# Will this change to a Trainium2 kernel pass its check?

The kernel runs 3 model parts in a row (beit, dsv2, gptneo) on the 8 cores of one Trainium2 chip. It is written with Tile and Bass and kept as a source tree under src/, which a build step joins into one file. The check builds it, runs it in the instruction-level simulator with the race detector on, and compares the outputs with a reference. The source before the change passes.

## The change

~~~diff
--- a/src/beit/finish.py
+++ b/src/beit/finish.py
@@ -8,7 +8,7 @@
 def parts(t):
     return t.y0p0, t.y0p1, t.y0p2, t.y0p3
 def piece(nc, arena, c, t, s, p):
-    ls, g = first_column("beit_ls_m"), first_column("dsv2_g_a")
+    ls = first_column("beit_ls_m")
     y, part, ks = arena.bank(SUM[p], 128), (t.yall0, t.yall1, t.yall2, t.yall3)[p], slice(2 * p, 2 * p + 2)
     own = parts(t)[p]
     accumulate(nc, y, ((c.eye[:], part[:, r, :, :]) for r in range(8))).then_inc(s.pe, 1)
@@ -17,14 +17,10 @@
         last = nc.vector.scalar_tensor_tensor(own[:, k % 2, :], y[:, (k % 2) * 64:(k % 2 + 1) * 64], c.cols_a[:, ls + k:ls + k + 1],
                                               t.x1bT[:, k, :], ALU.mult, ALU.add)
     last.then_inc(s.dve, 1)
-    nc.vector.wait_ge(s.dve, 3 * p + 1)
+    nc.vector.wait_ge(s.dve, 2 * p + 1)
     nc.vector.tensor_tensor(t.sq[:, ks, :], own[:], own[:], ALU.mult).then_inc(s.dve, 1)
-    for half in range(2):
-        gains = c.cols_b[:, g + 8 * half + 2 * p:g + 8 * half + 2 * p + 2].unsqueeze(2).broadcast_to([128, 2, 64])
-        nc.vector.tensor_tensor(t.y0g[:, half, ks, :], own[:], gains, ALU.mult)
-    nc.vector.tensor_copy(t.y0T[:, :, ks, :], own[:].unsqueeze(1).broadcast_to([128, 2, 2, 64])).then_inc(s.dve, 1)
 def squares(nc, arena, c, t, s, p):
-    nc.tensor.wait_ge(s.dve, 3 * p + 2)
+    nc.tensor.wait_ge(s.dve, 2 * p + 2)
     for k in (2 * p, 2 * p + 1):
         row = nc.tensor.matmul(arena.bank(6, 64), c.ones[:], t.sq[:, k, :], start=k == 0, stop=k == 7)
         col = nc.tensor.matmul(arena.bank(7, 1, rows=64), t.sq[:, k, :], c.ones[:, 0:1], start=k == 0, stop=k == 7)
@@ -33,18 +29,16 @@
     for p in range(4):
         piece(nc, arena, c, t, s, p)
         if p:
+            latents.project(nc, arena, parts(t)[p - 1], d, s, p - 1)
             squares(nc, arena, c, t, s, p - 1)
-        if p in (1, 2):
-            latents.project(nc, arena, t, d, s, p - 1)
+    for last in latents.project(nc, arena, parts(t)[3], d, s, 3):
+        last.then_inc(s.pe, 1)
     squares(nc, arena, c, t, s, 3).then_inc(s.pe, 1)
-    latents.project(nc, arena, t, d, s, 2)
-    for last in latents.project(nc, arena, t, d, s, 3):
-        last.then_inc(s.pe, 1)
-    nc.scalar.wait_ge(s.pe, 5)
+    nc.scalar.wait_ge(s.pe, 7)
     inv_root(nc, s, 0, t.rinv[:], arena.bank(6, 64), c.eps6[:], 1.0 / 1024)
     r = d.small[0:64, 0:1]
     inv_root(nc, s, 2, r, arena.bank(7, 1, rows=64), c.eps6[0:64, :], 1.0 / 1024)
-    return 7, 4, 12, 0
+    return 7, 4, 8, 0
 def rows(nc, arena, c, t, pieces, s):
     for i, bank in enumerate(ROWS):
         tp = arena.bank16(bank)
--- a/src/beit/plan.py
+++ b/src/beit/plan.py
@@ -37,7 +37,6 @@
     "beit.ysrc2": ("down", 12288, [128, 8, 2, 64], BF16),
     "beit.ysrc3": ("down", 14336, [128, 8, 2, 64], BF16),
     "beit.hid": ("down", 24576, [128, 4, 512], BF16),
-    "beit.y0T": ("act", 11264, [128, 2, 8, 64], BF16),
     "beit.y0p0": ("act", 8192, [128, 2, 64], BF16),
     "beit.y0p1": ("act", 8448, [128, 2, 64], BF16),
     "beit.y0p2": ("act", 8704, [128, 2, 64], BF16),
@@ -47,7 +46,6 @@
     "beit.yrow2": ("raw", 27648, [128, 1024], BF16),
     "beit.yrow3": ("const", 7296, [128, 1024], BF16),
     "beit.sq": ("act", 6656, [128, 8, 64], BF16),
-    "beit.y0g": ("act", 4096, [128, 2, 8, 64], BF16),
     "beit.rinv": ("act", 7680, [128, 64], F32),
     "beit.stats": ("act", 13312, [128, 4, 2, 6], F32),
     "beit.aggr": ("act", 13504, [128, 4, 2], F32),
--- a/src/beit/stages.py
+++ b/src/beit/stages.py
@@ -16,11 +16,14 @@
         at = k.load(done, "beit.x0", "beit.lsr")
         pid = nc.sync.partition_id()
         at = stream.rows(nc, k.s, done, (*loads.own_rows(t, k.ins, pid), *dsv2_loads.own_rows(d, k.ins, pid)), [t.xown, d.kcs], at)
-        k.load(done, "dsv2.wqr", "dsv2.wg0", at)
+        at = k.load(done, "dsv2.wqr", "dsv2.wqr", at)
+        at = stream.rows(nc, k.s, done, dsv2_loads.own_tiles(d, k.ins, pid), [d.gown, d.wkvo], at)
+        k.load(done, "beit.wo", "dsv2.lift", at)
     consts.build(nc, k.c)
-    with k.tc.tile_critical(name="pid", done={(k.s.pool, 1): []}):
-        k.pid = nc.gpsimd.partition_id()
+    with k.tc.tile_critical(name="pid", done={(k.s.pool, 1): [], (k.s.dve, 1): []}):
+        k.pid, k.on_dve = nc.gpsimd.partition_id(), nc.vector.partition_id()
         nc.gpsimd.nop().then_inc(k.s.pool, 1)
+        nc.vector.nop().then_inc(k.s.dve, 1)
 def vectors(k):
     arena, c, s, t, done = k.arena, k.c, k.s, k.b, {}
     with k.tc.tile_critical(name="beit_vec", done=done):
@@ -41,15 +44,16 @@
                              t.gb, c.eye, c.flip, c.ones, c.first, c.rows_a, c.rows_b, c.eps6, *arena.banks])
 def feed_forward(k):
     nc, tc, arena, c, s, t = k.nc, k.tc, k.arena, k.c, k.s, k.b
-    land = [t.mixr, t.hall0, t.hall1, t.yall0, t.yall1, t.yall2, t.yall3, *dsv2.landing(k), k.d.rall]
-    with tc.collective(replica_groups=EVERY, shared_outs=[x[:] for x in land], sems=12) as cc:
+    land = [t.mixr, t.hall0, t.hall1, t.yall0, t.yall1, t.yall2, t.yall3, k.d.hT, k.d.rall, k.d.wkv]
+    with tc.collective(replica_groups=EVERY, shared_outs=[x[:] for x in land], sems=13) as cc:
         scatter(cc, 0, t.mixr[:], t.mixT[:], "R p (S c) -> S p R c")
-        dsv2.fold_query(k)
+        dsv2.fold(k)
+        gather(cc, 12, k.d.wkv[:], k.d.wkvs[:])
         vectors(k)
         done = {}
         with tc.tile_critical(name="beit_out", done=done):
             nc.sync.wait_ge(s.pe, 1)
-            k.load(done, "dsv2.wkvr2", "dsv2.lift")
+            k.load(done, "beit.wdn", "dsv2.wg0")
             warm(nc, arena, c, 4, 8)
             at = out_proj.project(nc, arena, c, t, s)
             warm(nc, arena, c, 4, 8)
@@ -65,7 +69,7 @@
         done = {}
         with tc.tile_critical(name="beit_mlp", done=done):
             nc.sync.wait_ge(s.pe, 1)
-            k.load(done, "beit.wdn", "dsv2.wo")
+            k.load(done, "dsv2.wo", "dsv2.wg2")
             warm(nc, arena, c, 6, 12)
             at = mlp.up(nc, arena, c, t, s)
             done[(s.pe, at[0])] = [t.wup[:], t.hall0[:], t.hall1[:]]
@@ -85,15 +89,15 @@
     with tc.tile_critical(name="beit_end", done=done):
         nc.scalar.preload_act_table_set("natural_log_exp_and_others")
         at = finish.run(nc, arena, c, t, k.d, s)
-        done.update({(s.dve, 3 * p + 1): [y[:]] for p, y in enumerate(finish.parts(t))})
+        done.update({(s.dve, 2 * p + 1): [y[:]] for p, y in enumerate(finish.parts(t))})
         done[(s.act, 2)] = [t.rinv[:]]
-        settle(done, s, at, [t.yall0, t.yall1, t.yall2, t.yall3, t.y0g, t.y0T, t.x1bT, t.sq, k.d.wkvr, k.d.small,
-                             c.eye, c.ones, c.cols_a, c.cols_b, c.eps6, *arena.banks])
+        settle(done, s, at, [t.yall0, t.yall1, t.yall2, t.yall3, t.x1bT, t.sq, k.d.wkv, k.d.small,
+                             c.eye, c.ones, c.cols_a, c.eps6, *arena.banks])
 def rows(k):
     arena, t, s, done, pieces = k.arena, k.b, k.s, {}, dsv2.landing(k)
     with k.tc.tile_critical(name="beit_rows", done=done):
         at = finish.rows(k.nc, arena, k.c, t, pieces, s)
-        settle(done, s, at, [*pieces, *finish.row_tiles(t), k.c.eye, *[arena.banks[i] for i in finish.ROWS]])
+        settle(done, s, at, [k.d.hT, *finish.row_tiles(t), k.c.eye, *[arena.banks[i] for i in finish.ROWS]])
 def output(k):
     for i, rows in enumerate(finish.row_tiles(k.b)):
         k.out(k.outs[0][i * 128:(i + 1) * 128, :], rows[:])
--- a/src/common/order.py
+++ b/src/common/order.py
@@ -1,11 +1,10 @@
 ORDER = (
     "beit.x0", "beit.x1", "beit.x2", "beit.x3", "beit.wq", "beit.wk", "beit.wv", "beit.hank0", "beit.hank1", "beit.bor", "beit.lsr",
     "dsv2.wqr", "beit.wo", "beit.wup",
-    "dsv2.cos", "dsv2.sin", "dsv2.grow",
-    "dsv2.wkvr0", "dsv2.wkvr1", "dsv2.wg0",
-    "dsv2.wkvr2", "dsv2.wkvr3", "dsv2.lift",
-    "beit.wdn", "dsv2.wo",
-    "gptneo.k0", "gptneo.k1", "dsv2.wu0",
+    "dsv2.cos", "dsv2.sin", "dsv2.grow", "dsv2.lift",
+    "beit.wdn", "dsv2.wg0",
+    "dsv2.wo", "dsv2.wg2",
+    "gptneo.k0", "gptneo.k1", "dsv2.wu0", "dsv2.wu2",
     "dsv2.wg1", "dsv2.wu1", "dsv2.sg1", "dsv2.su1", "dsv2.wd0", "dsv2.wd1", "dsv2.wd2", "dsv2.wd3",
     "gptneo.wq", "gptneo.wk", "gptneo.wv", "gptneo.v0", "gptneo.v1", "gptneo.wo",
 )
--- a/src/dsv2/attention.py
+++ b/src/dsv2/attention.py
@@ -1,11 +1,14 @@
+import concourse.bass as bass
 from concourse import mybir
 from src.common.consts import first_column
 from src.common.softmax import attend
 ALU = mybir.AluOpType
-def scale_residual(nc, c, t, s):
+def residual(nc, c, t, s, pid):
     g = first_column("dsv2_g_m")
+    nc.vector.tensor_copy(t.resid[:].unsqueeze(1), t.hT[:, bass.ds(pid % 4, 1), 2:8, :, :]).then_inc(s.dve, 1)
+    nc.vector.wait_ge(s.dve, 1)
     for m in range(2):
-        nc.vector.tensor_scalar(t.residg[:, m, :].rearrange("p (r c) -> p r c", r=6), t.resid[:, 2:8, m, :],
+        nc.vector.tensor_scalar(t.residg[:, m, :].rearrange("p (r c) -> p r c", r=6), t.resid[:, :, m, :],
                                 c.cols_b[:, g + m:g + m + 1], None, ALU.mult)
 def run(nc, arena, c, t, s, at):
     def scores(tiles):
--- a/src/dsv2/config.py
+++ b/src/dsv2/config.py
@@ -1,5 +1,5 @@
 SCALE = 0.093819419
 HID_TILES = [128] * 6 + [112]
-SPLIT = 384
+SPLIT = 256, 384
 HALVES = slice(0, 192), slice(192, 384)
 
--- a/src/dsv2/experts.py
+++ b/src/dsv2/experts.py
@@ -7,7 +7,7 @@
 ACT = mybir.ActivationFunctionType
 def half(nc, arena, t, s, w, name, bank, j, m, tokens=slice(0, 384)):
     n = HID_TILES[j]
-    for part in {0: (f"w{name}0",), 3: (f"w{name}1",), 5: (f"s{name}1",)}.get(j, ()) if m == 0 else ():
+    for part in {0: (f"w{name}0",), 2: (f"w{name}2",), 3: (f"w{name}1",), 5: (f"s{name}1",)}.get(j, ()) if m == 0 else ():
         load = NUMBER["dsv2." + part]
         nc.tensor.wait_ge(s.ring[load % RING], 16 * (load // RING + 1))
     for r in range(8):
--- a/src/dsv2/latents.py
+++ b/src/dsv2/latents.py
@@ -1,21 +1,14 @@
 from concourse import mybir
 from src.common.consts import first_column
 from src.common.norms import inv_root
-from src.common.order import NUMBER
-from src.common.sems import RING
 ALU = mybir.AluOpType
 ACT = mybir.ActivationFunctionType
-def project(nc, arena, b, t, s, p):
-    for part in (p // 2 * 2, p // 2 * 2 + 1) if p % 2 == 0 else ():
-        load = NUMBER[f"dsv2.wkvr{part}"]
-        nc.tensor.wait_ge(s.ring[load % RING], 16 * (load // RING + 1))
-    nc.tensor.wait_ge(s.dve, 3 * p + 3)
+def project(nc, arena, y0, t, s, p):
+    nc.tensor.wait_ge(s.dve, 2 * p + 1)
     last = []
     for out, cols in ((arena.bank(0, rows=64), slice(0, 512)), (arena.bank(3, 64, rows=64), slice(512, 576))):
         for k in (2 * p, 2 * p + 1):
-            for half in range(2):
-                mm = nc.tensor.matmul(out, b.y0g[:, half, k, :], t.wkvr[:, 8 * half + k, cols],
-                                      start=k == 0 and half == 0, stop=k == 7 and half == 1)
+            mm = nc.tensor.matmul(out, y0[:, k % 2, :], t.wkv[:, k, cols], start=k == 0, stop=k == 7)
         last.append(mm)
     return last
 def norm(nc, arena, c, t, s):
--- a/src/dsv2/lift.py
+++ b/src/dsv2/lift.py
@@ -1,9 +1,9 @@
 from src.common.order import NUMBER
 from src.common.pe import accumulate, empty
 from src.common.sems import RING
-from src.dsv2.attention import scale_residual
-def run(nc, arena, c, t, s):
-    scale_residual(nc, c, t, s)
+from src.dsv2.attention import residual
+def run(nc, arena, c, t, s, pid):
+    residual(nc, c, t, s, pid)
     nc.vector.tensor_copy(t.latv[:].rearrange("p k (r c) -> p k r c", r=6),
                           t.lat[:, 2:8, 0:4, :].rearrange("p r k c -> p k r c")).then_inc(s.dve, 1)
     load = NUMBER["dsv2.lift"]
@@ -13,7 +13,7 @@
         accumulate(nc, out, ((t.lift[:, k, h * 256:h * 256 + 128], t.lat[:, 2:8, k, :]) for k in range(4))).then_inc(s.pe, 1)
         nc.scalar.wait_ge(s.pe, h + 1)
         empty(nc, s, True, t.kn[:, h, :], out)
-    nc.tensor.wait_ge(s.dve, 1)
+    nc.tensor.wait_ge(s.dve, 2)
     for j in range(3):
         out = arena.bank((5, 6, 3)[j], 256)
         if j == 2:
@@ -22,5 +22,5 @@
         accumulate(nc, out, ((t.latv[:, k, j * 128:(j + 1) * 128], v[:, k, :, :]) for k in range(4))).then_inc(s.pe, 1)
         nc.vector.wait_ge(s.pe, 3 + j)
         empty(nc, s, False, t.v[:, j, :], out)
-    return 5, 2, 4, 0
+    return 5, 2, 5, 0
 
--- a/src/dsv2/loads.py
+++ b/src/dsv2/loads.py
@@ -6,13 +6,10 @@
     out = {"dsv2.wqr": (t.wqr[:], tiles(ins["dsv2_w_q"][:, :]), t.wqr),
            "dsv2.lift": (t.lift[:], tiles(ins["dsv2_w_lift"][:, :]), t.lift),
            "dsv2.wo": (t.wo[:], tiles(ins["dsv2_w_o"][:, :]), t.wo)}
-    for n, first in enumerate((0, 8, 4, 12)):
-        k = slice(first, first + 4)
-        out[f"dsv2.wkvr{n}"] = (t.wkvr[:, k, :], tiles(ins["dsv2_w_kv"][:, :])[:, k, :], t.wkvr)
     for w, name, a, b in ((t.wg, "g", "dsv2_w_gate", "dsv2_w_sg"), (t.wu, "u", "dsv2_w_up", "dsv2_w_su")):
         expert = tiles(ins[a][0, :, :])
-        out[f"dsv2.w{name}0"] = (w[:, :, 0:SPLIT], expert[:, :, 0:SPLIT], w)
-        out[f"dsv2.w{name}1"] = (w[:, :, SPLIT:704], expert[:, :, SPLIT:704], w)
+        for part, cols in (("0", slice(0, SPLIT[0])), ("2", slice(*SPLIT)), ("1", slice(SPLIT[1], 704))):
+            out[f"dsv2.w{name}{part}"] = (w[:, :, cols], expert[:, :, cols], w)
         out[f"dsv2.s{name}1"] = (w[:, :, 704:880], tiles(ins[b][:, :]), w)
     down, shared = ins["dsv2_w_down"], ins["dsv2_w_sd"]
     out["dsv2.wd0"] = (t.wd[:, 0:5, :], tiles(down[0, 0:640, :]), t.wd)
@@ -27,4 +24,9 @@
     own = bass.ds((pid * 64 + 256) % 384, 64)
     for q, name in ((0, "cos"), (3, "sin")):
         yield t.kcs[:, q * 32:(q + 1) * 32], ins["dsv2_" + name][own, :]
+def own_tiles(t, ins, pid):
+    for n in range(2):
+        rows = bass.ds(pid * 128 + 1024 * n, 128)
+        yield t.gown[:, n:n + 1], ins["dsv2_g_a"][rows].unsqueeze(1)
+        yield t.wkvo[:, n, :], ins["dsv2_w_kv"][rows, :]
 
--- a/src/dsv2/out_proj.py
+++ b/src/dsv2/out_proj.py
@@ -26,7 +26,7 @@
         for tokens in parts:
             cores = slice(tokens.start // 64, tokens.stop // 64)
             last = nc.vector.tensor_tensor(t.x2T[:, m, tokens].rearrange("p (r c) -> p r c", c=64),
-                                           where(m, tokens).rearrange("p (r c) -> p r c", c=64), t.resid[:, 2:8, m, :][:, cores, :], ALU.add)
+                                           where(m, tokens).rearrange("p (r c) -> p r c", c=64), t.resid[:, cores, m, :], ALU.add)
         last.then_inc(s.dve, 1)
         nc.vector.wait_ge(s.dve, dve + 1)
         nc.vector.tensor_tensor(t.sq[:, m, :], t.x2T[:, m, :], t.x2T[:, m, :], ALU.mult).then_inc(s.dve, 1)
--- a/src/dsv2/plan.py
+++ b/src/dsv2/plan.py
@@ -1,7 +1,9 @@
 from src.common.arena import BF16, F32
 TABLE = {
     "dsv2.wqr": ("raw", 0, [128, 16, 384], BF16),
-    "dsv2.wkvr": ("raw", 12288, [128, 16, 576], BF16),
+    "dsv2.wkv": ("raw", 12288, [128, 8, 576], BF16),
+    "dsv2.wkvo": ("raw", 21504, [128, 2, 576], BF16),
+    "dsv2.wkvs": ("raw", 23808, [128, 576], BF16),
     "dsv2.wqc": ("attn", 0, [128, 8, 512], BF16),
     "dsv2.lift": ("attn", 17408, [128, 4, 512], BF16),
     "dsv2.wo": ("attn", 21504, [128, 16, 256], BF16),
@@ -9,6 +11,9 @@
     "dsv2.wu": ("up", 0, [128, 16, 880], BF16),
     "dsv2.wd": ("down", 0, [128, 7, 2048], BF16),
     "dsv2.diag": ("act", 2048, [128, 16, 128], BF16),
+    "dsv2.down": ("act", 6144, [128, 2, 128], BF16),
+    "dsv2.gown": ("const", 9984, [128, 2], BF16),
+    "dsv2.gownf": ("const", 10016, [128, 2], F32),
     "dsv2.qtab": ("const", 3200, [128, 384], F32),
     "dsv2.cs": ("const", 4736, [128, 3, 128], BF16),
     "dsv2.kcs": ("const", 5504, [64, 128], BF16),
@@ -20,16 +25,13 @@
     "dsv2.krot": ("const", 8960, [64, 2, 64], BF16),
     "dsv2.ktmp": ("const", 9216, [64, 2, 64], F32),
     "dsv2.small": ("const", 9728, [128, 64], F32),
-    "dsv2.hT0": ("attn", 8192, [128, 8, 2, 64], BF16),
-    "dsv2.hT1": ("attn", 10240, [128, 8, 2, 64], BF16),
-    "dsv2.hT2": ("attn", 12288, [128, 8, 2, 64], BF16),
-    "dsv2.hT3": ("attn", 14336, [128, 8, 2, 64], BF16),
+    "dsv2.hT": ("attn", 8192, [128, 4, 8, 2, 64], BF16),
     "dsv2.rall": ("act", 0, [1, 8, 64], F32),
     "dsv2.rq": ("act", 2048, [128, 384], F32),
     "dsv2.lat": ("early", 8192, [128, 8, 5, 64], BF16),
     "dsv2.mix0": ("early", 13312, [128, 8, 384], BF16),
     "dsv2.mix1": ("early", 19456, [128, 8, 384], BF16),
-    "dsv2.resid": ("early", 25600, [128, 8, 2, 64], BF16),
+    "dsv2.resid": ("early", 25600, [128, 6, 2, 64], BF16),
     "dsv2.qn": ("early", 27648, [128, 2, 384], BF16),
     "dsv2.qr": ("early", 29184, [128, 2, 384], BF16),
     "dsv2.kn": ("early", 30720, [128, 2, 384], BF16),
--- a/src/dsv2/query.py
+++ b/src/dsv2/query.py
@@ -3,7 +3,7 @@
 ALU = mybir.AluOpType
 BANKS = (4, 1, 2, 7)
 def piece(nc, arena, t, p, outputs=range(4)):
-    h = (t.hT0, t.hT1, t.hT2, t.hT3)[p]
+    h = t.hT[:, p, :, :, :]
     for n in outputs:
         for k in range(2):
             mm = nc.tensor.matmul(arena.bank(BANKS[n], 384), t.wqc[:, 2 * p + k, n * 128:(n + 1) * 128], h[:, 2:8, k, :],
--- a/src/dsv2/stages.py
+++ b/src/dsv2/stages.py
@@ -7,18 +7,15 @@
 from src.common.warm import warm
 from src.dsv2 import attention as mix
 from src.dsv2.config import HALVES
-from src.dsv2.start import landing
 from src.dsv2 import down as out_sums, experts as hidden, finish as total, latents, lift, out_proj, query
 from src.gptneo import stages as gptneo
 def attention(k):
-    nc, tc, arena, c, s, t, b = k.nc, k.tc, k.arena, k.c, k.s, k.d, k.b
-    hT = landing(k)
-    with tc.collective(replica_groups=EVERY, shared_outs=[x[:] for x in (t.resid, t.lat, t.mix0, t.mix1)], sems=4) as cc:
-        scatter(cc, 2, beit.flat(t.resid), b.y0T[:].rearrange("p d (s k) c -> p (d s) (k c)", k=2))
+    nc, tc, arena, c, s, t = k.nc, k.tc, k.arena, k.c, k.s, k.d
+    with tc.collective(replica_groups=EVERY, shared_outs=[x[:] for x in (t.lat, t.mix0, t.mix1)], sems=3) as cc:
         done = {}
         with tc.tile_critical(name="dsv2_entry", done=done):
             nc.sync.wait_ge(s.pe, 3)
-            k.load(done, "gptneo.k0", "dsv2.wu0")
+            k.load(done, "gptneo.k0", "dsv2.wu2")
             at = latents.norm(nc, arena, c, t, s)
             query.piece(nc, arena, t, 0)
             query.piece(nc, arena, t, 1)
@@ -28,16 +25,16 @@
             at = query.roots(nc, arena, c, t, s, at)
             done[(s.dve, at[2])] = [arena.banks[3][:]]
             at = query.last_piece(nc, arena, t, s, at)
-            settle(done, s, at, [t.wqc, t.latn, t.ktmp, t.krot, t.kcs, t.small, *hT, t.rall, t.rq, t.qn, t.qr, t.qtab,
+            settle(done, s, at, [t.wqc, t.latn, t.ktmp, t.krot, t.kcs, t.small, t.hT, t.rall, t.rq, t.qn, t.qr, t.qtab,
                                  c.eye, c.ones32, c.cols_b, c.eps6, *[arena.banks[i] for i in (1, 2, 4, 7)]])
-        gather(cc, 3, beit.flat(t.lat), t.lsrc[:].rearrange("p k c -> p (k c)"))
+        gather(cc, 2, beit.flat(t.lat), t.lsrc[:].rearrange("p k c -> p (k c)"))
         beit.rows(k)
         done = {}
         with tc.tile_critical(name="dsv2_mix", done=done):
-            at = lift.run(nc, arena, c, t, s)
+            at = lift.run(nc, arena, c, t, s, k.on_dve)
             at, first = mix.run(nc, arena, c, t, s, at)
             done[(s.act, first)] = [t.mixs0[:]]
-            settle(done, s, at, [t.lat, t.latv, t.lift, t.kn, t.v, t.qn, t.qr, t.p, t.pt, t.small, t.mixs1, t.resid, t.residg,
+            settle(done, s, at, [t.lat, t.latv, t.lift, t.kn, t.v, t.qn, t.qr, t.p, t.pt, t.small, t.mixs1, t.hT, t.resid, t.residg,
                                  c.eye, c.mask, c.cols_b, *arena.banks])
         for h, (dst, src) in enumerate(((t.mix0, t.mixs0), (t.mix1, t.mixs1))):
             gather(cc, h, dst[:], src[:])
--- a/src/dsv2/start.py
+++ b/src/dsv2/start.py
@@ -1,7 +1,11 @@
 from src.common.sems import settle
 from src.dsv2 import config, weights
-def fold_query(k):
+def fold(k):
     s, t, done = k.s, k.d, {}
+    with k.tc.tile_critical(name="dsv2_fold", done=done):
+        at = weights.fold_own(k.nc, k.arena, k.c, t, s, (0, 0, 0, 0))
+        settle(done, s, at, [t.gown, t.gownf, t.down, t.wkvo, t.wkvs, k.c.eye, k.arena.banks[3], k.arena.banks[7]])
+    done = {}
     with k.tc.tile_critical(name="dsv2_fold_q", done=done):
         at = weights.fold_query(k.nc, k.arena, k.c, t, s)
         settle(done, s, at, [t.diag, t.wqr, t.wqc, k.c.eye, k.c.cols_b, *[k.arena.banks[i] for i in (0, 1, 2, 6)]])
@@ -11,5 +15,5 @@
         at = weights.tables(k.nc, k.arena, k.c, t, s, config.SCALE)
         settle(done, s, at, [t.cs, t.cst, t.kcs, t.grow, t.gates, t.qtab, k.c.eye, k.c.ones, k.arena.banks[1], k.arena.banks[7]])
 def landing(k):
-    return k.d.hT0, k.d.hT1, k.d.hT2, k.d.hT3
+    return [k.d.hT[:, p, :, :, :] for p in range(4)]
 
--- a/src/dsv2/weights.py
+++ b/src/dsv2/weights.py
@@ -1,7 +1,7 @@
 from concourse import mybir
 from src.common.consts import first_column
 from src.common.order import NUMBER
-from src.common.pe import empty, turn
+from src.common.pe import accumulate, empty, turn
 from src.common.sems import RING
 ALU = mybir.AluOpType
 def diagonals(nc, c, t, s):
@@ -30,6 +30,24 @@
     nc.vector.tensor_copy(w[:, :, :, 192:224], w[:, :, :, 160:192])
     nc.vector.tensor_copy(w[:, :, :, 224:256], w[:, :, :, 128:160]).then_inc(s.dve, 1)
     return 8, 4, 13, 0
+def fold_own(nc, arena, c, t, s, at):
+    pe, act, dve, pool = at
+    nc.vector.wait_ge(s.rows, 128)
+    nc.vector.tensor_copy(t.gownf[:], t.gown[:]).then_inc(s.dve, 1)
+    nc.vector.wait_ge(s.dve, dve + 1)
+    for n in range(2):
+        last = nc.vector.tensor_scalar(t.down[:, n, :], c.eye[:], t.gownf[:, n:n + 1], None, ALU.mult)
+    last.then_inc(s.dve, 1)
+    nc.tensor.wait_ge(s.rows, 128)
+    nc.tensor.wait_ge(s.dve, dve + 2)
+    for bank, cols in ((7, slice(0, 512)), (3, slice(512, 576))):
+        out = arena.bank(bank, cols.stop - cols.start)
+        accumulate(nc, out, ((t.down[:, n, :], t.wkvo[:, n, cols]) for n in range(2))).then_inc(s.pe, 1)
+    nc.scalar.wait_ge(s.pe, pe + 1)
+    empty(nc, s, True, t.wkvs[:, 0:512], arena.bank(7))
+    nc.vector.wait_ge(s.pe, pe + 2)
+    empty(nc, s, False, t.wkvs[:, 512:576], arena.bank(3, 64))
+    return pe + 2, act + 1, dve + 3, pool
 def tables(nc, arena, c, t, s, scale):
     for name, engine in (("grow", nc.tensor), ("cos", nc.vector), ("sin", nc.vector)):
         load = NUMBER["dsv2." + name]
~~~

## Review

The change replaces the separate dsv2.wkvr loads by a folded, gathered dsv2.wkv, drops the scatter of y0T, and moves loads between stages. The first question is where each stage of src/beit/stages.py places its collectives, loads and waits before the change.

~~~text
$ cat -n src/beit/stages.py | sed -n '1,80p'
1	from src.beit import attention as mix
2	from src.beit import finish, loads, mlp, norm_in, out_proj, qkv
3	from src.common import consts, stream
4	from src.common.exchange import EVERY, gather, scatter
5	from src.common.sems import settle
6	from src.common.warm import warm
7	from src.dsv2 import loads as dsv2_loads
8	from src.dsv2 import start as dsv2
9	def flat(x):
10	    return x[:].rearrange("p r k c -> p r (k c)")
11	def start(k):
12	    nc, t, d = k.nc, k.b, k.d
13	    nc.scalar.preload_act_table_set("natural_log_exp_and_others")
14	    done = {}
15	    with k.tc.tile_critical(name="loads_in", done=done):
16	        at = k.load(done, "beit.x0", "beit.lsr")
17	        pid = nc.sync.partition_id()
18	        at = stream.rows(nc, k.s, done, (*loads.own_rows(t, k.ins, pid), *dsv2_loads.own_rows(d, k.ins, pid)), [t.xown, d.kcs], at)
19	        k.load(done, "dsv2.wqr", "dsv2.wg0", at)
20	    consts.build(nc, k.c)
21	    with k.tc.tile_critical(name="pid", done={(k.s.pool, 1): []}):
22	        k.pid = nc.gpsimd.partition_id()
23	        nc.gpsimd.nop().then_inc(k.s.pool, 1)
24	def vectors(k):
25	    arena, c, s, t, done = k.arena, k.c, k.s, k.b, {}
26	    with k.tc.tile_critical(name="beit_vec", done=done):
27	        at = out_proj.vectors(k.nc, arena, c, t, s)
28	        settle(done, s, at, [t.lsa, t.lsr, t.bls, c.cols_a, c.ones, arena.banks[3]])
29	def attention(k):
30	    nc, tc, arena, c, s, t = k.nc, k.tc, k.arena, k.c, k.s, k.b
31	    done = {}
32	    with tc.tile_critical(name="beit_in", done=done):
33	        warm(nc, arena, c, 5, 12)
34	        consts.load_first(nc, c, s, k.ins)
35	        consts.load_columns(nc, c, s, k.ins)
36	        at = norm_in.run(nc, arena, c, t, s)
37	        done.update({(s.dve, at[2] + 1): [c.cols_a[:]], (s.dve, at[2] + 3): [c.cols_b[:]]})
38	        at = qkv.run(nc, arena, c, t, s, at)
39	        at = mix.run(nc, arena, c, t, s, at)
40	        settle(done, s, at, [t.x, t.h, t.hT, t.stats, t.aggr, t.small, t.wq, t.wk, t.wv, t.qT, t.kT, t.v, t.p, t.pt, t.mixT, t.hank,
41	                             t.gb, c.eye, c.flip, c.ones, c.first, c.rows_a, c.rows_b, c.eps6, *arena.banks])
42	def feed_forward(k):
43	    nc, tc, arena, c, s, t = k.nc, k.tc, k.arena, k.c, k.s, k.b
44	    land = [t.mixr, t.hall0, t.hall1, t.yall0, t.yall1, t.yall2, t.yall3, *dsv2.landing(k), k.d.rall]
45	    with tc.collective(replica_groups=EVERY, shared_outs=[x[:] for x in land], sems=12) as cc:
46	        scatter(cc, 0, t.mixr[:], t.mixT[:], "R p (S c) -> S p R c")
47	        dsv2.fold_query(k)
48	        vectors(k)
49	        done = {}
50	        with tc.tile_critical(name="beit_out", done=done):
51	            nc.sync.wait_ge(s.pe, 1)
52	            k.load(done, "dsv2.wkvr2", "dsv2.lift")
53	            warm(nc, arena, c, 4, 8)
54	            at = out_proj.project(nc, arena, c, t, s)
55	            warm(nc, arena, c, 4, 8)
56	            at = out_proj.norm(nc, arena, c, t, s, at)
57	            done[(s.act, at[1])] = [t.hs0[:]]
58	            done[(s.dve, at[2])] = [t.hs1[:]]
59	            at = out_proj.turn_residual(nc, arena, c, t, s, at)
60	            settle(done, s, at, [t.mixr, t.wo, t.lsa, t.xown, t.bor, t.x1, t.stats, t.aggr, t.small, t.hn, t.x1bT, t.bls, c.eye, c.eye32, c.halves, c.ones,
61	                                 c.cols_a, c.eps6, *[arena.banks[i] for i in (0, 2, 3, 4, 5, 7)]])
62	        for p in range(2):
63	            gather(cc, 1 + p, flat((t.hall0, t.hall1)[p]), (t.hs0, t.hs1)[p][:].rearrange("p k c -> p (k c)"))
64	        dsv2.tables(k)
65	        done = {}
66	        with tc.tile_critical(name="beit_mlp", done=done):
67	            nc.sync.wait_ge(s.pe, 1)
68	            k.load(done, "beit.wdn", "dsv2.wo")
69	            warm(nc, arena, c, 6, 12)
70	            at = mlp.up(nc, arena, c, t, s)
71	            done[(s.pe, at[0])] = [t.wup[:], t.hall0[:], t.hall1[:]]
72	            at = mlp.down(nc, arena, t, s, at)
73	            for p, y in enumerate((t.ysrc0, t.ysrc1, t.ysrc2, t.ysrc3)):
74	                done.setdefault((s.act, at[1] - 6 + 2 * p), []).append(y[:])
75	            settle(done, s, at, [t.wdn, t.hid, c.cols_a, c.ones, c.eye, *arena.banks])
76	        for p in range(4):
77	            scatter(cc, 3 + p, flat((t.yall0, t.yall1, t.yall2, t.yall3)[p]), flat((t.ysrc0, t.ysrc1, t.ysrc2, t.ysrc3)[p]))
78	        last_sums(k)
79	        for p, (dst, src) in enumerate(zip(dsv2.landing(k), finish.parts(t))):
80	            gather(cc, 7 + p, flat(dst), src[:].rearrange("p k c -> p (k c)"))
~~~

The lines show gathers 7 to 10 landing in the hT pieces and loads issued in beit_out and beit_mlp. The four added own_tiles transfers share s.rows with the older ones: who waits on s.rows, and for which counts?

~~~text
$ grep -rnE 's\.rows|own_rows|stream\.|\.sp\b|on_dve|\.pid\b|partition_id' src
src/schedule.py:24:        return stream.issue(self.nc, self.s, self.loads, done, first, last, at)
src/common/stream.py:10:        nc.sync.nop().then_inc(s.sp, 1)
src/common/stream.py:11:        done[(s.sp, at + i + 1)] = [tensor[:]]
src/common/stream.py:15:        nc.sync.dma_start(dst, src).then_inc(s.rows, 16)
src/common/stream.py:16:    nc.sync.nop().then_inc(s.sp, 1)
src/common/stream.py:17:    done[(s.sp, at + 1)] = [x[:] for x in tensors]
src/common/sems.py:4:        self.pe, self.act, self.dve, self.pool, self.sp = (tc.alloc_semaphore(n) for n in ("pe", "act", "dve", "pool", "sp"))
src/beit/stages.py:17:        pid = nc.sync.partition_id()
src/beit/stages.py:18:        at = stream.rows(nc, k.s, done, (*loads.own_rows(t, k.ins, pid), *dsv2_loads.own_rows(d, k.ins, pid)), [t.xown, d.kcs], at)
src/beit/stages.py:22:        k.pid = nc.gpsimd.partition_id()
src/beit/out_proj.py:33:    nc.vector.wait_ge(s.rows, 64)
src/beit/loads.py:18:def own_rows(t, ins, pid):
src/dsv2/stages.py:83:        at = out_sums.last_tokens(nc, arena, t, s, k.pid)
src/dsv2/weights.py:43:    nc.vector.wait_ge(s.rows, 64)
src/dsv2/loads.py:26:def own_rows(t, ins, pid):
~~~

The grep over src/ listed the two waits on s.rows, both on nc.vector for 64 (src/beit/out_proj.py:33, src/dsv2/weights.py:43), while the change adds four transfers. This look asks how many row transfers src/beit/loads.py issues and which tiles they write.

~~~text
$ cat -n src/beit/loads.py | sed -n '1,60p'
1	import concourse.bass as bass
2	from src.beit import config
3	def tiles(ap):
4	    return ap.rearrange("(k p) n -> p k n", p=128)
5	def windows(ins, h):
6	    row = ins["beit_pos_bias"][h:h + 1, 0:config.HANKEL]
7	    return bass.AP(tensor=row.tensor, offset=row.offset, ap=[[1, 128], [1, config.HANKEL]])
8	def loads(t, ins):
9	    out = {f"beit.x{i}": (t.x[:, i, :], ins["beit_x"][i * 128:(i + 1) * 128, :], t.x) for i in range(4)}
10	    out |= {f"beit.hank{h}": (t.hank[:, h, :], windows(ins, h), t.hank) for h in range(2)}
11	    for name, w, key in (("wq", t.wq, "w_q"), ("wk", t.wk, "w_k"), ("wv", t.wv, "w_v")):
12	        out["beit." + name] = (w[:], ins["beit_" + key][:, :].rearrange("(p k) n -> p k n", k=8), w)
13	    for name, w, key in (("wo", t.wo, "w_o"), ("wup", t.wup, "w_up"), ("wdn", t.wdn, "w_down")):
14	        out["beit." + name] = (w[:], tiles(ins["beit_" + key][:, :]), w)
15	    for name, row, key in (("bor", t.bor, "b_o"), ("lsr", t.lsr, "ls_a")):
16	        out["beit." + name] = (row[:], ins["beit_" + key][:].unsqueeze(0), row)
17	    return out
18	def own_rows(t, ins, pid):
19	    x = ins["beit_x"][bass.ds(pid * 64, 64), :]
20	    for n in range(2):
21	        yield t.xown[64 * n:64 * n + 64, :], x[:, 512 * n:512 * n + 512]
~~~

The diff adds, drops or reshapes tiles in the act, raw, attn, early and const regions. This look asks which offsets and sizes src/dsv2/plan.py gives to the neighbours of the new tiles.

~~~text
$ cat -n src/dsv2/plan.py | sed -n '1,70p'
1	from src.common.arena import BF16, F32
2	TABLE = {
3	    "dsv2.wqr": ("raw", 0, [128, 16, 384], BF16),
4	    "dsv2.wkvr": ("raw", 12288, [128, 16, 576], BF16),
5	    "dsv2.wqc": ("attn", 0, [128, 8, 512], BF16),
6	    "dsv2.lift": ("attn", 17408, [128, 4, 512], BF16),
7	    "dsv2.wo": ("attn", 21504, [128, 16, 256], BF16),
8	    "dsv2.wg": ("gate", 0, [128, 16, 880], BF16),
9	    "dsv2.wu": ("up", 0, [128, 16, 880], BF16),
10	    "dsv2.wd": ("down", 0, [128, 7, 2048], BF16),
11	    "dsv2.diag": ("act", 2048, [128, 16, 128], BF16),
12	    "dsv2.qtab": ("const", 3200, [128, 384], F32),
13	    "dsv2.cs": ("const", 4736, [128, 3, 128], BF16),
14	    "dsv2.kcs": ("const", 5504, [64, 128], BF16),
15	    "dsv2.cst": ("const", 7936, [128, 2, 96], BF16),
16	    "dsv2.grow": ("const", 8960, [1, 384], BF16),
17	    "dsv2.gates": ("const", 5760, [128, 2, 384], BF16),
18	    "dsv2.lsrc": ("const", 7296, [128, 5, 64], BF16),
19	    "dsv2.latn": ("const", 7936, [64, 512], BF16),
20	    "dsv2.krot": ("const", 8960, [64, 2, 64], BF16),
21	    "dsv2.ktmp": ("const", 9216, [64, 2, 64], F32),
22	    "dsv2.small": ("const", 9728, [128, 64], F32),
23	    "dsv2.hT0": ("attn", 8192, [128, 8, 2, 64], BF16),
24	    "dsv2.hT1": ("attn", 10240, [128, 8, 2, 64], BF16),
25	    "dsv2.hT2": ("attn", 12288, [128, 8, 2, 64], BF16),
26	    "dsv2.hT3": ("attn", 14336, [128, 8, 2, 64], BF16),
27	    "dsv2.rall": ("act", 0, [1, 8, 64], F32),
28	    "dsv2.rq": ("act", 2048, [128, 384], F32),
29	    "dsv2.lat": ("early", 8192, [128, 8, 5, 64], BF16),
30	    "dsv2.mix0": ("early", 13312, [128, 8, 384], BF16),
31	    "dsv2.mix1": ("early", 19456, [128, 8, 384], BF16),
32	    "dsv2.resid": ("early", 25600, [128, 8, 2, 64], BF16),
33	    "dsv2.qn": ("early", 27648, [128, 2, 384], BF16),
34	    "dsv2.qr": ("early", 29184, [128, 2, 384], BF16),
35	    "dsv2.kn": ("early", 30720, [128, 2, 384], BF16),
36	    "dsv2.v": ("early", 32256, [128, 3, 256], BF16),
37	    "dsv2.pt": ("early", 33792, [128, 2, 3, 384], BF16),
38	    "dsv2.p": ("early", 38400, [128, 3, 384], BF16),
39	    "dsv2.latv": ("act", 2048, [128, 4, 384], BF16),
40	    "dsv2.mixs0": ("act", 5120, [128, 384], BF16),
41	    "dsv2.mixs1": ("act", 5888, [128, 384], BF16),
42	    "dsv2.x2T": ("raw", 24576, [128, 2, 384], F32),
43	    "dsv2.residg": ("act", 6656, [128, 2, 384], BF16),
44	    "dsv2.xgs0": ("early", 35328, [128, 192], BF16),
45	    "dsv2.xgs1": ("early", 35712, [128, 192], BF16),
46	    "dsv2.xgs2": ("early", 36096, [128, 384], BF16),
47	    "dsv2.sq": ("early", 36864, [128, 2, 384], BF16),
48	    "dsv2.ssrow": ("early", 38400, [1, 384], F32),
49	    "dsv2.x2n": ("act", 5376, [128, 3, 256], F32),
50	    "dsv2.xg0": ("early", 0, [128, 8, 384], BF16),
51	    "dsv2.xg1": ("early", 6144, [128, 8, 384], BF16),
52	    "dsv2.ssall": ("early", 40960, [8, 384], F32),
53	    "dsv2.rst": ("early", 27648, [128, 384], F32),
54	    "dsv2.rstg": ("early", 29184, [128, 2, 384], F32),
55	    "dsv2.t1": ("early", 32256, [128, 2, 384], F32),
56	    "dsv2.t2": ("early", 35328, [128, 2, 384], F32),
57	    "dsv2.sil": ("early", 38400, [128, 2, 384], BF16),
58	    "dsv2.hid": ("act", 0, [128, 7, 384], BF16),
59	    "dsv2.ysrc0": ("early", 13312, [128, 2048], BF16),
60	    "dsv2.ysrc1": ("early", 17408, [128, 2048], BF16),
61	    "dsv2.ysrc2": ("early", 21504, [128, 2048], BF16),
62	    "dsv2.yall0": ("gate", 0, [128, 8, 256], BF16),
63	    "dsv2.yall1": ("gate", 4096, [128, 8, 256], BF16),
64	    "dsv2.y16all": ("gate", 12288, [128, 8, 256], BF16),
65	    "dsv2.y1all0": ("up", 0, [128, 8, 256], BF16),
66	    "dsv2.y1all1": ("up", 4096, [128, 8, 256], BF16),
67	    "dsv2.y1all2": ("up", 8192, [128, 8, 256], BF16),
68	    "dsv2.four": ("up", 12288, [128, 4, 256], F32),
69	    "dsv2.y16s": ("gate", 22016, [128, 16, 16], BF16),
70	    "dsv2.y1n0": ("gate", 25088, [128, 256], BF16),
~~~

The diff places new tiles beside those of the first layer. This look asks which offsets src/beit/plan.py gives in the raw, act, attn and const regions.

~~~text
$ cat -n src/beit/plan.py | sed -n '1,75p'
1	from src.common.arena import BF16, F32
2	TABLE = {
3	    "beit.wq": ("early", 0, [128, 8, 128], BF16),
4	    "beit.wk": ("early", 2048, [128, 8, 128], BF16),
5	    "beit.wv": ("early", 4096, [128, 8, 128], BF16),
6	    "beit.wo": ("early", 6144, [128, 8, 1024], BF16),
7	    "beit.wup": ("early", 22528, [128, 8, 512], BF16),
8	    "beit.wdn": ("early", 30720, [128, 4, 1024], BF16),
9	    "beit.hank": ("early", 38912, [128, 2, 896], BF16),
10	    "beit.x": ("down", 0, [128, 4, 1024], BF16),
11	    "beit.h": ("down", 8192, [128, 4, 1024], BF16),
12	    "beit.hT": ("down", 16384, [128, 8, 512], BF16),
13	    "beit.qT": ("down", 24576, [128, 512], BF16),
14	    "beit.kT": ("down", 25600, [128, 512], BF16),
15	    "beit.v": ("down", 26624, [128, 4, 128], BF16),
16	    "beit.mixT": ("down", 27648, [128, 512], BF16),
17	    "beit.pt": ("down", 8192, [128, 2, 4, 512], BF16),
18	    "beit.p": ("act", 2048, [128, 3, 512], BF16),
19	    "beit.x1": ("down", 16384, [128, 512], F32),
20	    "beit.hn": ("down", 18432, [128, 512], BF16),
21	    "beit.xown": ("up", 0, [128, 512], BF16),
22	    "beit.lsa": ("up", 1024, [128, 512], BF16),
23	    "beit.bor": ("up", 2048, [1, 1024], BF16),
24	    "beit.lsr": ("up", 4096, [1, 1024], BF16),
25	    "beit.hs0": ("act", 8192, [128, 4, 64], BF16),
26	    "beit.hs1": ("act", 8704, [128, 4, 64], BF16),
27	    "beit.x1bT": ("act", 9216, [128, 8, 64], F32),
28	    "beit.hall0": ("up", 10240, [128, 8, 4, 64], BF16),
29	    "beit.hall1": ("up", 14336, [128, 8, 4, 64], BF16),
30	    "beit.yall0": ("up", 18432, [128, 8, 2, 64], BF16),
31	    "beit.yall1": ("up", 20480, [128, 8, 2, 64], BF16),
32	    "beit.yall2": ("up", 22528, [128, 8, 2, 64], BF16),
33	    "beit.yall3": ("up", 24576, [128, 8, 2, 64], BF16),
34	    "beit.mixr": ("up", 26624, [128, 8, 64], BF16),
35	    "beit.ysrc0": ("down", 8192, [128, 8, 2, 64], BF16),
36	    "beit.ysrc1": ("down", 10240, [128, 8, 2, 64], BF16),
37	    "beit.ysrc2": ("down", 12288, [128, 8, 2, 64], BF16),
38	    "beit.ysrc3": ("down", 14336, [128, 8, 2, 64], BF16),
39	    "beit.hid": ("down", 24576, [128, 4, 512], BF16),
40	    "beit.y0T": ("act", 11264, [128, 2, 8, 64], BF16),
41	    "beit.y0p0": ("act", 8192, [128, 2, 64], BF16),
42	    "beit.y0p1": ("act", 8448, [128, 2, 64], BF16),
43	    "beit.y0p2": ("act", 8704, [128, 2, 64], BF16),
44	    "beit.y0p3": ("act", 8960, [128, 2, 64], BF16),
45	    "beit.yrow0": ("act", 8448, [128, 1024], BF16),
46	    "beit.yrow1": ("act", 10496, [128, 1024], BF16),
47	    "beit.yrow2": ("raw", 27648, [128, 1024], BF16),
48	    "beit.yrow3": ("const", 7296, [128, 1024], BF16),
49	    "beit.sq": ("act", 6656, [128, 8, 64], BF16),
50	    "beit.y0g": ("act", 4096, [128, 2, 8, 64], BF16),
51	    "beit.rinv": ("act", 7680, [128, 64], F32),
52	    "beit.stats": ("act", 13312, [128, 4, 2, 6], F32),
53	    "beit.aggr": ("act", 13504, [128, 4, 2], F32),
54	    "beit.small": ("act", 13568, [128, 64], F32),
55	    "beit.gb": ("act", 13856, [128, 2, 8], F32),
56	    "beit.bls": ("act", 13824, [128, 8], F32),
57	}
~~~

New raw tiles end at 24960 bytes. The hazards are the rows count, the const and attn neighbours, the split weight loads, the hT lifetime and the changed counts. The rows waits stay at 64 while fold_own waits for 128; the const neighbours of gown at 9984 and gownf at 10016 are still unknown. This look asks which bytes src/common/consts.py takes in the const region.

~~~text
$ cat -n src/common/consts.py | sed -n '1,80p'
1	from concourse import mybir
2	from src.common.arena import BF16, F32, P
3	ALU = mybir.AluOpType
4	MASKED = -(2.0 ** 100)
5	TABLE = {
6	    "const.eye": ("const", 0, [P, P], BF16),
7	    "const.flip": ("const", 256, [P, P], BF16),
8	    "const.ones": ("const", 512, [P, P], BF16),
9	    "const.mask": ("const", 768, [P, P], BF16),
10	    "const.eye32": ("const", 1024, [P, P], F32),
11	    "const.ones32": ("const", 1536, [P, P], F32),
12	    "const.halves": ("const", 10240, [P, P], F32),
13	    "const.rows_a": ("const", 2048, [P, P], BF16),
14	    "const.rows_b": ("const", 2304, [P, P], BF16),
15	    "const.cols_a": ("const", 2560, [P, 64], F32),
16	    "const.cols_b": ("const", 2816, [P, 64], F32),
17	    "const.first": ("const", 3136, [P, 2, 8], BF16),
18	    "const.eps6": ("const", 3072, [P, 1], F32),
19	    "const.eps5": ("const", 3104, [P, 1], F32),
20	}
21	COLUMNS = {
22	    "a": [("beit_b_q", 1), ("beit_b_k", 1), ("beit_b_v", 1), ("beit_g_m", 8),
23	          ("beit_b_m", 8), ("beit_b_up", 4), ("beit_b_down", 8), ("beit_ls_m", 8), ("gptneo_b_o", 16)],
24	    "b": [("dsv2_g_a", 16), ("dsv2_g_c", 4), ("dsv2_g_m", 2), ("gptneo_g_a", 16), ("gptneo_b_a", 16)],
25	}
26	def first_column(name):
27	    for group in COLUMNS.values():
28	        at = 0
29	        for key, n in group:
30	            if key == name:
31	                return at
32	            at += n
33	    raise KeyError(name)
34	def build(nc, c):
35	    g = nc.gpsimd
36	    g.memset(c.ones[:], 1.0)
37	    g.memset(c.ones32[:], 1.0)
38	    g.affine_select(c.eye[:], c.ones[:], [[-1, P]], ALU.is_equal, 0.0, base=0, channel_multiplier=1)
39	    g.affine_select(c.flip[:], c.ones[:], [[1, P]], ALU.is_equal, 0.0, base=1 - P, channel_multiplier=1)
40	    g.affine_select(c.eye32[:], c.ones32[:], [[-1, P]], ALU.is_equal, 0.0, base=0, channel_multiplier=1)
41	    g.memset(c.halves[:], 0.0)
42	    for at in (-64, 0, 64):
43	        g.affine_select(c.halves[:], c.halves[:], [[-1, P]], ALU.not_equal, 0.5, base=at, channel_multiplier=1)
44	    g.memset(c.eps6[:], 1e-6)
45	    g.memset(c.eps5[:], 1e-5)
46	    g.memset(c.mask[:], 0.0)
47	    g.affine_select(c.mask[:], c.mask[:], [[-1, P]], ALU.is_ge, MASKED, base=0, channel_multiplier=1)
48	def load_columns(nc, c, s, ins):
49	    for group, rows, sem in (("a", c.rows_a, s.cols_a), ("b", c.rows_b, s.cols_b)):
50	        at = 0
51	        for key, n in COLUMNS[group]:
52	            nc.scalar.dma_start(rows[at:at + n, :], ins[key][:].rearrange("(k p) -> k p", p=P)).then_inc(sem, 16)
53	            at += n
54	def load_first(nc, c, s, ins):
55	    for n, key in enumerate(("beit_g_a", "beit_b_a")):
56	        nc.scalar.dma_start(c.first[:, n, :], ins[key][:].rearrange("(p k) -> p k", k=8)).then_inc(s.first, 16)
57	def turn_columns(nc, arena, c, s, group, bank):
58	    n = sum(n for _, n in COLUMNS[group])
59	    rows, sem = (c.rows_a, s.cols_a) if group == "a" else (c.rows_b, s.cols_b)
60	    nc.tensor.wait_ge(sem, 16 * len(COLUMNS[group]))
61	    nc.tensor.transpose(arena.bank16(bank)[:, 0:n], rows[0:n, :], c.eye[0:n, 0:n]).then_inc(s.pe, 1)
62	def keep_columns(nc, arena, c, s, group, bank):
63	    n = sum(n for _, n in COLUMNS[group])
64	    cols = c.cols_a if group == "a" else c.cols_b
65	    nc.vector.tensor_copy(cols[:, 0:n], arena.bank16(bank)[:, 0:n]).then_inc(s.dve, 1)
~~~

The diff adds wg2 and wu2, waited for at j equal to 2 and m equal to 0 in half(). This look asks in which order src/dsv2/experts.py calls half.

~~~text
$ cat -n src/dsv2/experts.py | sed -n '1,80p'
1	from concourse import mybir
2	from src.common.norms import inv_root
3	from src.common.order import NUMBER
4	from src.common.sems import RING
5	from src.dsv2.config import HALVES, HID_TILES
6	ALU = mybir.AluOpType
7	ACT = mybir.ActivationFunctionType
8	def half(nc, arena, t, s, w, name, bank, j, m, tokens=slice(0, 384)):
9	    n = HID_TILES[j]
10	    for part in {0: (f"w{name}0",), 3: (f"w{name}1",), 5: (f"s{name}1",)}.get(j, ()) if m == 0 else ():
11	        load = NUMBER["dsv2." + part]
12	        nc.tensor.wait_ge(s.ring[load % RING], 16 * (load // RING + 1))
13	    for r in range(8):
14	        mm = nc.tensor.matmul(arena.bank(bank, 384, rows=n)[:, tokens], w[:, 2 * r + m, j * 128:j * 128 + n], (t.xg0, t.xg1)[m][:, r, tokens],
15	                              start=m == 0 and r == 0 and tokens.start == 0, stop=m == 1 and r == 7)
16	    return mm
17	def inverse_root(nc, arena, c, t, s):
18	    ss = arena.bank(4, 384)
19	    nc.tensor.matmul(ss, c.ones32[0:8, :], t.ssall[:], start=True, stop=True).then_inc(s.pe, 1)
20	    nc.scalar.wait_ge(s.pe, 3)
21	    inv_root(nc, s, 0, t.rst[:], ss, c.eps6[:], 1.0 / 2048)
22	    nc.vector.wait_ge(s.act, 2)
23	    for i in range(2):
24	        nc.vector.tensor_tensor(t.rstg[:, i, :], t.rst[:], t.gates[:, i, :], ALU.mult).then_inc(s.dve, 1)
25	def up(nc, arena, c, t, s):
26	    for tokens in HALVES:
27	        for j in range(2):
28	            half(nc, arena, t, s, t.wg, "g", j, j, 0, tokens)
29	            half(nc, arena, t, s, t.wu, "u", 2 + j, j, 0, tokens)
30	    for j, n in enumerate(HID_TILES):
31	        b = j % 2
32	        if j >= 2:
33	            nc.tensor.wait_ge(s.dve, 3 * (j - 2) + 3)
34	            half(nc, arena, t, s, t.wg, "g", b, j, 0)
35	        half(nc, arena, t, s, t.wg, "g", b, j, 1).then_inc(s.pe, 1)
36	        if j >= 2:
37	            nc.tensor.wait_ge(s.dve, 3 * (j - 2) + 4)
38	            half(nc, arena, t, s, t.wu, "u", 2 + b, j, 0)
39	        half(nc, arena, t, s, t.wu, "u", 2 + b, j, 1).then_inc(s.pe, 1)
40	        if j == 0:
41	            inverse_root(nc, arena, c, t, s)
42	        of_gate, of_up = (1, 2) if j == 0 else (2 * j + 2, 2 * j + 3)
43	        t1, t2, sil = t.t1[0:n, b, :], t.t2[0:n, b, :], t.sil[0:n, b, :]
44	        scale = t.rst[0:n, :] if j == 6 else t.rstg[0:n, 1 if j == 5 else 0, :]
45	        nc.vector.wait_ge(s.pe, of_gate)
46	        if j == 0:
47	            nc.vector.wait_ge(s.dve, 2)
48	        nc.vector.tensor_tensor(t1, arena.bank(b, 384, rows=n), t.rst[0:n, :], ALU.mult).then_inc(s.dve, 1)
49	        nc.scalar.wait_ge(s.dve, 3 * j + 3)
50	        nc.scalar.activation(sil, t1, ACT.Silu).then_inc(s.act, 1)
51	        nc.vector.wait_ge(s.pe, of_up)
52	        nc.vector.tensor_tensor(t2, arena.bank(2 + b, 384, rows=n), scale, ALU.mult).then_inc(s.dve, 1)
53	        nc.vector.wait_ge(s.act, j + 3)
54	        nc.vector.wait_ge(s.dve, 3 * j + 4)
55	        nc.vector.tensor_tensor(t.hid[0:n, j, :], t2, sil, ALU.mult).then_inc(s.dve, 1)
56	    return 15, 9, 23, 0
~~~

The order of critical sections on one engine decides whether the wait for 128 rows precedes the waits for 64. This look asks where docs/ describes tile_critical, its done map and the order in which the scheduler places instructions.

~~~text
$ grep -rnE 'tile_critical|shared_outs|semaphore race|priority|program order' docs
(library or docs, not printed)
~~~

Apart from halves at 10240, the other const tiles end at 9984 or below, and gownf ends at 10024, so gown and gownf share no byte with them; up() reaches j=2, m=0 after j=0 and 1. The docs grep points to 02-tile.md lines 86 to 140 on foreign writes, instruction order and done. What rules there govern the order of sections on an engine?

~~~text
$ cat -n docs/trainium-docs/programming-models/02-tile.md | sed -n '78,157p'
(library or docs, not printed)
~~~

The order rules decide whether fold runs before the waits for 64. This look asks what src/dsv2/weights.py waits for in fold_query and tables, and which engines and banks they use.

~~~text
$ cat -n src/dsv2/weights.py | sed -n '1,80p'
1	from concourse import mybir
2	from src.common.consts import first_column
3	from src.common.order import NUMBER
4	from src.common.pe import empty, turn
5	from src.common.sems import RING
6	ALU = mybir.AluOpType
7	def diagonals(nc, c, t, s):
8	    g = first_column("dsv2_g_a")
9	    for k in range(8):
10	        for j in (k, 8 + k):
11	            d = nc.vector.tensor_scalar(t.diag[:, j, :], c.eye[:], c.cols_b[:, g + j:g + j + 1], None, ALU.mult)
12	        d.then_inc(s.dve, 1)
13	    return 0, 0, 8, 0
14	def fold_query(nc, arena, c, t, s):
15	    load = NUMBER["dsv2.wqr"]
16	    nc.tensor.wait_ge(s.ring[load % RING], 16 * (load // RING + 1))
17	    diagonals(nc, c, t, s)
18	    for k in range(8):
19	        out = arena.bank((0, 2, 1, 6)[k % 4], 384)
20	        if k >= 4:
21	            nc.tensor.wait_ge((s.act, s.dve)[k % 2], k // 2 - 1 + 8 * (k % 2))
22	        nc.tensor.wait_ge(s.dve, k + 1)
23	        nc.tensor.matmul(out, t.diag[:, k, :], t.wqr[:, k, :], start=True, stop=False)
24	        nc.tensor.matmul(out, t.diag[:, 8 + k, :], t.wqr[:, 8 + k, :], start=False, stop=True).then_inc(s.pe, 1)
25	        (nc.scalar, nc.vector)[k % 2].wait_ge(s.pe, k + 1)
26	        empty(nc, s, k % 2 == 0, t.wqc[:, k, :].rearrange("p (h c) -> p h c", h=2)[:, :, 0:192], out.rearrange("p (h c) -> p h c", h=2))
27	    w = t.wqc[:, :, :].rearrange("p k (h c) -> p k h c", h=2)
28	    nc.vector.wait_ge(s.act, 4)
29	    nc.vector.wait_ge(s.dve, 12)
30	    nc.vector.tensor_copy(w[:, :, :, 192:224], w[:, :, :, 160:192])
31	    nc.vector.tensor_copy(w[:, :, :, 224:256], w[:, :, :, 128:160]).then_inc(s.dve, 1)
32	    return 8, 4, 13, 0
33	def tables(nc, arena, c, t, s, scale):
34	    for name, engine in (("grow", nc.tensor), ("cos", nc.vector), ("sin", nc.vector)):
35	        load = NUMBER["dsv2." + name]
36	        engine.wait_ge(s.ring[load % RING], 16 * (load // RING + 1))
37	    gates = arena.bank(1, 384)
38	    nc.tensor.matmul(gates, c.ones[0:1, :], t.grow[:], start=True, stop=True).then_inc(s.pe, 1)
39	    cos, sin = (t.cst[:, n, :].rearrange("p (i c) -> p i c", i=3) for n in range(2))
40	    nc.vector.tensor_copy(t.cs[:, :, 0:64].rearrange("p i (d c) -> p i d c", d=2), cos.unsqueeze(2).broadcast_to([128, 3, 2, 32]))
41	    nc.vector.tensor_copy(t.cs[:, :, 96:128], sin)
42	    nc.vector.tensor_scalar(t.cs[:, :, 64:96], sin, -1.0, None, ALU.mult).then_inc(s.dve, 1)
43	    nc.vector.wait_ge(s.rows, 64)
44	    nc.vector.tensor_copy(t.kcs[:, 32:64], t.kcs[:, 0:32])
45	    nc.vector.tensor_scalar(t.kcs[:, 64:96], t.kcs[:, 96:128], -1.0, None, ALU.mult)
46	    nc.vector.memset(t.gates[64:128, 1, :], 1.0)
47	    out = arena.bank16(7)
48	    nc.tensor.wait_ge(s.dve, 1)
49	    turn(nc, out, (t.cs[:, i, :] for i in range(3)), c.eye).then_inc(s.pe, 1)
50	    nc.vector.wait_ge(s.pe, 1)
51	    nc.vector.tensor_copy(t.gates[:, 0, :], gates)
52	    nc.vector.tensor_copy(t.gates[0:64, 1, :], gates[0:64, :])
53	    nc.vector.wait_ge(s.pe, 2)
54	    nc.vector.tensor_scalar(t.qtab[:].rearrange("c (p i) -> c i p", i=3), out[:, 0:384].rearrange("c (i p) -> c i p", i=3),
55	                            scale, None, ALU.mult).then_inc(s.dve, 1)
56	    return 2, 0, 2, 0
~~~

The s.rows grep pointed to line 33 of src/beit/out_proj.py. This look asks what precedes that wait for 64 on nc.vector and what the section reads of xown.

~~~text
$ cat -n src/beit/out_proj.py | sed -n '1,80p'
1	from concourse import mybir
2	from src.beit.config import TILES
3	from src.common.consts import first_column
4	from src.common.norms import inv_root
5	from src.common.order import NUMBER
6	from src.common.pe import turn
7	from src.common.sems import RING
8	ALU = mybir.AluOpType
9	ACT = mybir.ActivationFunctionType
10	def spread(nc, arena, c, bank, row, stop=True):
11	    for n in range(2):
12	        mm = nc.tensor.matmul(arena.banks[bank][64 * n:64 * n + 64, :], c.ones[0:1, 0:64], row[:, n * 512:(n + 1) * 512], start=True, stop=stop)
13	    return mm
14	def vectors(nc, arena, c, t, s):
15	    bd, ls = first_column("beit_b_down"), first_column("beit_ls_m")
16	    for load in (NUMBER["beit.bor"], NUMBER["beit.lsr"]):
17	        nc.tensor.wait_ge(s.ring[load % RING], 16 * (load // RING + 1))
18	    spread(nc, arena, c, 3, t.lsr).then_inc(s.pe, 1)
19	    nc.vector.tensor_tensor(t.bls[:], c.cols_a[:, bd:bd + 8], c.cols_a[:, ls:ls + 8], ALU.mult).then_inc(s.dve, 1)
20	    nc.scalar.wait_ge(s.pe, 1)
21	    nc.scalar.copy(t.lsa[:], arena.bank(3)).then_inc(s.act, 1)
22	    return 1, 1, 1, 0
23	def project(nc, arena, c, t, s):
24	    load = NUMBER["beit.wo"]
25	    nc.tensor.wait_ge(s.ring[load % RING], 16 * (load // RING + 1))
26	    spread(nc, arena, c, 5, t.bor, stop=False)
27	    for k in range(8):
28	        for n in range(2):
29	            mm = nc.tensor.matmul(arena.banks[5][64 * n:64 * n + 64, :], t.mixr[:, k, :], t.wo[:, k, n * 512:(n + 1) * 512],
30	                                  start=False, stop=k == 7)
31	        if k in (0, 7):
32	            mm.then_inc(s.pe, 1)
33	    nc.vector.wait_ge(s.rows, 64)
34	    nc.vector.wait_ge(s.pe, 2)
35	    nc.vector.tensor_tensor(t.x1[:], arena.bank(5), t.lsa[:], ALU.mult).then_inc(s.dve, 1)
36	    nc.vector.wait_ge(s.dve, 1)
37	    nc.vector.tensor_tensor(t.x1[:], t.x1[:], t.xown[:], ALU.add).then_inc(s.dve, 1)
38	    nc.vector.wait_ge(s.dve, 2)
39	    nc.vector.bn_stats(t.stats[:, 0, 0, :], t.x1[:]).then_inc(s.dve, 1)
40	    nc.vector.wait_ge(s.dve, 3)
41	    nc.vector.bn_aggr(t.aggr[:, 0, :], t.stats[:, 0, 0, :]).then_inc(s.dve, 1)
42	    return 2, 0, 4, 0
43	def norm(nc, arena, c, t, s, at):
44	    pe, act, dve, pool = at
45	    g, b = first_column("beit_g_m"), first_column("beit_b_m")
46	    both, gap, var = arena.bank(2, 2), t.small[:, 0:1], t.small[:, 1:2]
47	    nc.tensor.wait_ge(s.dve, dve)
48	    nc.tensor.matmul(both, c.halves[:], t.aggr[:, 0, :], start=True, stop=True).then_inc(s.pe, 1)
49	    nc.vector.wait_ge(s.pe, pe + 1)
50	    nc.vector.tensor_tensor(gap, t.aggr[:, 0, 0:1], both[:, 0:1], ALU.subtract).then_inc(s.dve, 1)
51	    nc.vector.wait_ge(s.dve, dve + 1)
52	    nc.vector.scalar_tensor_tensor(var, gap, gap, both[:, 1:2], ALU.mult, ALU.add).then_inc(s.dve, 1)
53	    nc.scalar.wait_ge(s.dve, dve + 2)
54	    inv_root(nc, s, act, var, var, c.eps6[:])
55	    nc.vector.wait_ge(s.act, act + 2)
56	    nc.vector.tensor_scalar(t.hn[:], t.x1[:], both[:, 0:1], var, ALU.subtract, ALU.mult).then_inc(s.dve, 1)
57	    nc.tensor.wait_ge(s.dve, dve + 3)
58	    for p in range(2):
59	        turn(nc, arena.bank16((7, 3)[p]), (t.hn[:, k * 128:(k + 1) * 128] for k in (2 * p, 2 * p + 1)), c.eye).then_inc(s.pe, 1)
60	    for p, hs in enumerate((t.hs0, t.hs1)):
61	        tp = arena.bank16((7, 3)[p])
62	        (nc.scalar, nc.vector)[p].wait_ge(s.pe, pe + 2 + p)
63	        for i, j in enumerate(TILES[p]):
64	            n, k = j // 4, j % 4
65	            src = tp[:, k % 2 * 128 + n * 64:k % 2 * 128 + n * 64 + 64]
66	            gain, bias = c.cols_a[:, g + j:g + j + 1], c.cols_a[:, b + j:b + j + 1]
67	            if p:
68	                last = nc.vector.tensor_scalar(hs[:, i, :], src, gain, bias, ALU.mult, ALU.add)
69	            else:
70	                last = nc.scalar.activation(hs[:, i, :], src, ACT.Identity, bias=bias, scale=gain)
71	        last.then_inc((s.act, s.dve)[p], 1)
72	    return pe + 3, act + 3, dve + 4, pool
73	def turn_residual(nc, arena, c, t, s, at):
74	    pe, act, dve, pool = at
75	    xt = arena.bank(0)
76	    turn(nc, xt, (t.x1[:, k * 128:(k + 1) * 128] for k in range(4)), c.eye32).then_inc(s.pe, 1)
77	    nc.vector.wait_ge(s.pe, pe + 1)
78	    nc.vector.tensor_tensor(t.x1bT[:].rearrange("p (n k) t -> p k n t", n=2), xt.rearrange("p (k n t) -> p k n t", k=4, n=2),
79	                            t.bls[:].rearrange("p (n k) -> p k n", n=2).unsqueeze(3).broadcast_to([128, 4, 2, 64]), ALU.add).then_inc(s.dve, 1)
80	    return pe + 1, act, dve + 1, pool
~~~

fold shares bank 3 with vectors and bank 7 with tables and beit_out, so its wait for 128 likely comes first. The changed project and squares calls feed banks 0, 3, 6 and 7 beside the SUM banks. This look asks which banks src/beit/finish.py gives to SUM and ROWS and how rows reads the pieces.

~~~text
$ cat -n src/beit/finish.py | sed -n '1,75p'
1	from concourse import mybir
2	from src.common.consts import first_column
3	from src.common.norms import inv_root
4	from src.common.pe import accumulate, empty
5	from src.dsv2 import latents
6	ALU = mybir.AluOpType
7	SUM, ROWS = (1, 2, 4, 5), (6, 0, 5, 3)
8	def parts(t):
9	    return t.y0p0, t.y0p1, t.y0p2, t.y0p3
10	def piece(nc, arena, c, t, s, p):
11	    ls, g = first_column("beit_ls_m"), first_column("dsv2_g_a")
12	    y, part, ks = arena.bank(SUM[p], 128), (t.yall0, t.yall1, t.yall2, t.yall3)[p], slice(2 * p, 2 * p + 2)
13	    own = parts(t)[p]
14	    accumulate(nc, y, ((c.eye[:], part[:, r, :, :]) for r in range(8))).then_inc(s.pe, 1)
15	    nc.vector.wait_ge(s.pe, p + 1)
16	    for k in (2 * p, 2 * p + 1):
17	        last = nc.vector.scalar_tensor_tensor(own[:, k % 2, :], y[:, (k % 2) * 64:(k % 2 + 1) * 64], c.cols_a[:, ls + k:ls + k + 1],
18	                                              t.x1bT[:, k, :], ALU.mult, ALU.add)
19	    last.then_inc(s.dve, 1)
20	    nc.vector.wait_ge(s.dve, 3 * p + 1)
21	    nc.vector.tensor_tensor(t.sq[:, ks, :], own[:], own[:], ALU.mult).then_inc(s.dve, 1)
22	    for half in range(2):
23	        gains = c.cols_b[:, g + 8 * half + 2 * p:g + 8 * half + 2 * p + 2].unsqueeze(2).broadcast_to([128, 2, 64])
24	        nc.vector.tensor_tensor(t.y0g[:, half, ks, :], own[:], gains, ALU.mult)
25	    nc.vector.tensor_copy(t.y0T[:, :, ks, :], own[:].unsqueeze(1).broadcast_to([128, 2, 2, 64])).then_inc(s.dve, 1)
26	def squares(nc, arena, c, t, s, p):
27	    nc.tensor.wait_ge(s.dve, 3 * p + 2)
28	    for k in (2 * p, 2 * p + 1):
29	        row = nc.tensor.matmul(arena.bank(6, 64), c.ones[:], t.sq[:, k, :], start=k == 0, stop=k == 7)
30	        col = nc.tensor.matmul(arena.bank(7, 1, rows=64), t.sq[:, k, :], c.ones[:, 0:1], start=k == 0, stop=k == 7)
31	    return col
32	def run(nc, arena, c, t, d, s):
33	    for p in range(4):
34	        piece(nc, arena, c, t, s, p)
35	        if p:
36	            squares(nc, arena, c, t, s, p - 1)
37	        if p in (1, 2):
38	            latents.project(nc, arena, t, d, s, p - 1)
39	    squares(nc, arena, c, t, s, 3).then_inc(s.pe, 1)
40	    latents.project(nc, arena, t, d, s, 2)
41	    for last in latents.project(nc, arena, t, d, s, 3):
42	        last.then_inc(s.pe, 1)
43	    nc.scalar.wait_ge(s.pe, 5)
44	    inv_root(nc, s, 0, t.rinv[:], arena.bank(6, 64), c.eps6[:], 1.0 / 1024)
45	    r = d.small[0:64, 0:1]
46	    inv_root(nc, s, 2, r, arena.bank(7, 1, rows=64), c.eps6[0:64, :], 1.0 / 1024)
47	    return 7, 4, 12, 0
48	def rows(nc, arena, c, t, pieces, s):
49	    for i, bank in enumerate(ROWS):
50	        tp = arena.bank16(bank)
51	        for k in range(8):
52	            for r in range(2):
53	                last = nc.tensor.transpose(tp[64 * r:64 * r + 64, k * 128:(k + 1) * 128], pieces[k // 2][:, 2 * i + r, k % 2, :], c.eye[:])
54	        last.then_inc(s.pe, 1)
55	        (nc.scalar if i == 1 else nc.vector).wait_ge(s.pe, i + 1)
56	        empty(nc, s, i == 1, row_tiles(t)[i][:], tp)
57	    return 4, 1, 3, 0
58	def row_tiles(t):
59	    return t.yrow0, t.yrow1, t.yrow2, t.yrow3
~~~

In src/dsv2/lift.py the increments are residual copy, latv, and three emptyings, matching 5. Does the changed kernel pass with the weights folded per core and gathered?

## Verdict

1. The change folds two w_kv tiles per core, gathers them into wkv, copies resid from hT[pid % 4], and splits the gate and up loads.
2. Rows: eight transfers make 128, while out_proj.py:33 and weights.py:43 still wait for 64. fold_own waits for 128 on nc.vector; fold shares bank 3 with vectors and out_proj, and bank 7 with tables and out_proj, so it likely comes first.
3. Memory: wkv is raw 12288-21504, wkvo to 23808, wkvs to 24960; down is act 6144-6656, between diag and sq; gown 9984 and gownf 10016 lie between small's end 9984 and halves at 10240. x2T at raw 24576 shares bytes with wkvs and is placed under another name.
4. Counts: beit_end has pe 4+2+1=7, dve 2*4=8; fold pe 2, act 1, dve 3; lift dve 1+1+3=5. Scalar's wait for 7 covers squares, now last on PE.
5. y0p is listed done at 2p+1 although project reads it later. yrow0 at act 8448 overlaps y0p1 to y0p3, but its writer waits for PE transposes behind project.
6. Loads: w0 covers j 0 and 1, w2 covers j 2, w1 from 384; half waits at m 0.
7. Values: the old scatter gave core R piece R % 4; the fold has rows pid*128 and +1024.
8. Heaviest risk: a refusal of the DVE dynamic slice or 13 semaphores. No line read closes it; it is open, likely harmless.

Forecast: passes.

## The check

~~~text
tile_stack_beit_dsv2_gptneo.py: 47 modules, 1739 lines
Relative error of output 0 in the simulator: 3.510e-03
Relative error of output 1 in the simulator: 5.940e-03
Relative error of output 2 in the simulator: 6.601e-03
1 passed
~~~

## What the pass rests on

The check answered that the changed kernel passes, with errors of 3.510e-03, 5.940e-03 and 6.601e-03. The own-row transfers are marked as issued by s.sp but complete on s.rows, so the wait for 128 in fold_own appears to carry the fold. Does the run report a fault once nc.vector no longer waits there?

In fold_own of src/dsv2/weights.py nc.vector waits for s.rows to reach 128, the sum of eight transfers of 16, before it copies gown to gownf. The done value on s.sp only shows that the transfers were issued. The tensor wait for 128 stands on another engine and orders nothing ahead of this copy. Without the vector wait, no read line orders the two writes of gown before the DVE read, so the race detector should report the DMA write against that copy.

~~~diff
--- a/src/dsv2/weights.py
+++ b/src/dsv2/weights.py
@@ -32,7 +32,6 @@
     return 8, 4, 13, 0
 def fold_own(nc, arena, c, t, s, at):
     pe, act, dve, pool = at
-    nc.vector.wait_ge(s.rows, 128)
     nc.vector.tensor_copy(t.gownf[:], t.gown[:]).then_inc(s.dve, 1)
     nc.vector.wait_ge(s.dve, dve + 1)
     for n in range(2):
~~~

The likely result is a data race, a RaceCondition in the simulator on dsv2.gown, between a DMA write started by nc.sync and the DVE tensor_copy into gownf in fold_own.

~~~text
tile_stack_beit_dsv2_gptneo.py: 47 modules, 1738 lines
E   concourse.bass_interp.WorkerRaceCondition: Worker process crashed during simulation: 1 (exit code 1), 2 (exit code 1), 3 (exit code 1), 4 (exit code 1), 5 (exit code 1), 6 (exit code 1), 7 (exit code 1), 8 (exit code 1)
E   Worker 1 raised bass_rust.RaceCondition: Single-core race (core 0)
E   READ(timed_kernel/dsv2.gown_172) without proper synchronization with prior op WRITE(timed_kernel/dsv2.gown_172) that updates rows to 80, but this READ only waited on rows >= 0. The prior op is SDMA packets on HWDGE queue of SP (qSPDynamicHW) engines 0,1,2,3,4,5,6,7,8,9,10,11,12,13,14,15 (#16 on engine 0).
E   Prior Instruction I-293 :  SP DMACopy out=[dt.bfloat16@timed_kernel/dsv2.gown_172_set:[[2, 128], [1, 1]], R64[SP_bcreg0_lo:SP_bcreg0_hi]] in=[dt.bfloat16@dsv2_g_a_set:R[SP_tmp_3660][[1, 128], [1, 1]], R64[SP_bcreg0_lo:SP_bcreg0_hi]] queue=qSPDynamicHW mode=Copy oob_is_err=True cce_op=AluOpType.bypass single_packet=False ant_dge_precooked=True  update:S[rows]+=16 layer=timed_kernel
E   Current Instruction I-752 : DVE TensorCopy wait:S[dve]>=49 out=[dt.float32@timed_kernel/dsv2.gownf_173_set:[[2, 128], [1, 2]]] in=[dt.bfloat16@timed_kernel/dsv2.gown_172_set:[[2, 128], [1, 2]]]  update:S[dve]++1 layer=timed_kernel
E   Prior WRITE AP: PhysicalAccessPattern(ap=[[2, 128], [1, 1]], offset=0, dtype=dt.bfloat16, dynamic_ap_info=None, memref='timed_kernel/dsv2.gown_172', memsetref='timed_kernel/dsv2.gown_172_set', shape_register=None, bass_ap=None)
E   Current READ AP: PhysicalAccessPattern(ap=[[2, 128], [1, 2]], offset=0, dtype=dt.bfloat16, dynamic_ap_info=None, memref='timed_kernel/dsv2.gown_172', memsetref='timed_kernel/dsv2.gown_172_set', shape_register=None, bass_ap=None)
E   Shadow view of prior WRITE:154
E   Shadow view of current READ:345
E   Prior Instruction Traceback:
E     File "test_sim_stack_beit_dsv2_gptneo.py", line 1161, in test_tile_stack_beit_dsv2_gptneo
E       _rtest()
E     File "test_sim_stack_beit_dsv2_gptneo.py", line 867, in test_tile_stack_beit_dsv2_gptneo
E       _ret = tile_stack_beit_dsv2_gptneo_kernel(tc, ins, outs)
E     File "src/main.py:6, in tile_stack_beit_dsv2_gptneo_kernel
E       schedule__run(tc, ins, outs)
E     File "src/schedule.py:29, in schedule__run
E       beit_stages__start(k)
E     File "src/beit/stages.py:20, in beit_stages__start
E       at = common_stream__rows(nc, k.s, done, dsv2_loads__own_tiles(d, k.ins, pid), [d.gown, d.wkvo], at)
E     File "src/common/stream.py:15, in common_stream__rows
E       nc.sync.dma_start(dst, src).then_inc(s.rows, 16)
E   Current Instruction Traceback:
E     File "test_sim_stack_beit_dsv2_gptneo.py", line 1161, in test_tile_stack_beit_dsv2_gptneo
E       _rtest()
E     File "test_sim_stack_beit_dsv2_gptneo.py", line 867, in test_tile_stack_beit_dsv2_gptneo
E       _ret = tile_stack_beit_dsv2_gptneo_kernel(tc, ins, outs)
E     File "src/main.py:6, in tile_stack_beit_dsv2_gptneo_kernel
E       schedule__run(tc, ins, outs)
E     File "src/schedule.py:31, in schedule__run
E       beit_stages__feed_forward(k)
E     File "src/beit/stages.py:50, in beit_stages__feed_forward
E       dsv2_start__fold(k)
E     File "src/dsv2/start.py:6, in dsv2_start__fold
E       at = dsv2_weights__fold_own(k.nc, k.arena, k.c, t, s, (0, 0, 0, 0))
E     File "src/dsv2/weights.py:35, in dsv2_weights__fold_own
E       nc.vector.tensor_copy(t.gownf[:], t.gown[:]).then_inc(s.dve, 1)
E   caused by RuntimeError: in instruction I-752: OpDebugInfo(OpDebugInfoData { op_name: None, tensorizer_id: None, filename: Some("tile_stack_beit_dsv2_gptneo.py"), lineno: Some(724), bass_funcname: Some("dsv2_weights__fold_own"), kernel_name: Some("test_tile_stack_beit_dsv2_gptneo:timed_kernel"), 
E   (The other workers' errors are in this exception's `raised`, and on stderr.)
1 failed
~~~

## Why

The changed kernel passed. In src/common/stream.py each transfer issued by rows adds 16 to s.rows, while the s.sp value in done follows only the issue. In fold_own of src/dsv2/weights.py nc.vector waits for s.rows to reach 128, eight transfers, before it copies gown into gownf. Without that wait the run ended in a RaceCondition: the DVE read of dsv2.gown had waited on rows >= 0, and the earlier SP DMA write updates rows to 80. The runs do not isolate the waits left at 64, the wkv gather, the hT slices, the split loads or the changed counts. In these runs the gown copy raced without a DVE wait on s.rows and held behind 128; the source before the change, which passed, waited on DVE for 64 ahead of the printed reads of xown and kcs.

Read before the verdict: src/beit/stages.py:1-80, src/beit/loads.py:1-60, src/dsv2/plan.py:1-70, src/beit/plan.py:1-75, src/common/consts.py:1-80, src/dsv2/experts.py:1-80, docs/trainium-docs/programming-models/02-tile.md:78-157, src/dsv2/weights.py:1-80, src/beit/out_proj.py:1-80, src/beit/finish.py:1-75.
